# Will this change to a Trainium2 kernel pass its check?

The kernel runs 3 model parts in a row (siglip, confl, internlm) on the 8 cores of one Trainium2 chip. It is written with Tile and Bass and kept as a source tree under src/, which a build step joins into one file. The check builds it, runs it in the instruction-level simulator with the race detector on, and compares the outputs with a reference. The source before the change passes.

## The change

~~~diff
--- a/src/common/exchange.py
+++ b/src/common/exchange.py
@@ -58,6 +58,12 @@
     def grant_pieces(self, recv):
         for i, piece in enumerate(recv):
             self.grant(f"recv{i}", piece)
+    def mark(self):
+        sem = self._sem()
+        signal = self.cc.remote_sem_update_broadcast(sem, release=[])
+        inc = signal.ins.remote_sem_inc()
+        for _ in range(8):
+            self.cc.wait_inc(sem, inc // 8, block_collective=True)
     def claim(self, name):
         if name in self.credits:
             self.cc.wait_inc(*self.credits.pop(name), block_collective=True)
--- a/src/confl/ffn.py
+++ b/src/confl/ffn.py
@@ -14,6 +14,7 @@
     nc, s = e.nc, e.cf
     norm.center(e, x, xm, K, W, 1, s.h, s.sq[:, :, 0:W], [1, 2], {"x": src, "sq": s.sq}, AF.Silu, 5)
     arrived = e.X.centred(s.hall, s.rall, s.h, e.c.rs[:, 0:W])
+    e.X.mark()
     nc.gpsimd.tensor_scalar(s.xb[:], norm.spread(vec(s, f"b_{n}down"), W), 0.5, None, op0=OP.mult)
     nc.gpsimd.tensor_tensor(s.xb[:], s.xb[:], x, OP.add)
     return arrived
@@ -27,6 +28,7 @@
     s, b = e.cf, COL2["b_f1up"]
     f.up(e, s.hall, s.rall, K, s.f1up, FF, s.cols2[:, b : b + 4], AF.Silu, s.hid, [s.cols2])
     f.down(e, s.hid, FF, s.f1down, s.send, s.recv)
+    e.X.mark()
 def norm_second(e):
     s = e.cf
     arrived = normed(e, "f2", s.xf[:], s.xm, [s.xf, s.xm])
--- a/src/main.py
+++ b/src/main.py
@@ -10,7 +10,7 @@
 from src.siglip.config import SHARDS as SG_SHARDS
 from src.siglip.plan import ARRIVALS as SG_ARRIVALS, PLAN as SG_PLAN
 ALL = ("core_a", "core_b", "hbm")
-TRANSFERS = 40
+TRANSFERS = 47
 class Env:
     def __init__(self, tc, ins, outs):
         self.tc, self.nc, self.ins, self.outs = tc, tc.nc, ins, outs
--- a/src/schedule.py
+++ b/src/schedule.py
@@ -61,6 +61,7 @@
     cache.load_keys(e, range(9, 12))
     cf_qkv.qkv(e)
     arrived = cf_attn.attention(e)
+    e.X.mark()
     cf_proj.window(e)
     conv.bias(e)
     sg_ffn.turned(e)
--- a/src/siglip/attn.py
+++ b/src/siglip/attn.py
@@ -48,4 +48,5 @@
     }
     attn.attention(e, q, k, s.v, s.P, s.PT, s.top[:, 0:8], s.top[:, 8:16], send, DH, 0, windows, fill, tensors, (3, 7))
     e.X.scatter(s.mixr[:], s.mixs[:])
+    e.X.mark()
 
--- a/src/siglip/ffn.py
+++ b/src/siglip/ffn.py
@@ -37,6 +37,7 @@
 def down(e):
     s = e.sg
     f.down(e, s.hid, FF, s.wdown, s.send, s.recv)
+    e.X.mark()
 def total(e):
     s = e.sg
     def seed(ps, m0, size):
--- a/src/siglip/proj.py
+++ b/src/siglip/proj.py
@@ -13,5 +13,6 @@
     proj.project(e, K, W, [s.wo], s.xb, s.x1, s.xm, [0, 1, 2, 3, 4], used, recv=recv, bias=column(s, "b_v"), src=s.mixT)
     norm.center(e, s.x1, s.xm, K, W, 0, s.h, s.sq, [6, 7], {"x": [s.x1, s.xm], "sq": s.sq}, AF.Gelu_apprx_tanh, 5)
     e.X.centred(s.hall, s.rall, s.h, e.c.rs[:, 0:W])()
+    e.X.mark()
     nc.gpsimd.tensor_tensor(s.xb[:], s.x1[:], norm.spread(column(s, "b_down"), W), OP.add)
 
~~~

## Review

The change adds a method mark to src/common/exchange.py and calls it at six places, with TRANSFERS raised from 40 to 47. This look is to find how _sem, grant, claim and the transfers in src/common/exchange.py are written, and which semaphores and waits they use.

~~~text
$ cat -n src/common/exchange.py | sed -n '1,80p'
1	from concourse import mybir
2	from concourse.replica_groups import get_cc_xor_peer_info
3	class Exchange:
4	    def __init__(self, tc, cc):
5	        self.tc, self.cc, self.used, self.credits = tc, cc, 0, {}
6	    def _sem(self):
7	        self.used += 1
8	        return self.cc.sems[self.used - 1]
9	    def gather(self, every, mine, hold=False):
10	        self.sent(every, mine)(hold)
11	    def sent(self, every, mine):
12	        sem = self._sem()
13	        inc = self.cc.remote_dma_broadcast_einops(every, mine, remote_sem=sem, repeat="R p f -> S p R f")
14	        return lambda hold=False: self.cc.wait_inc(sem, inc, acquire=[every], block_collective=hold)
15	    def scatter(self, recv, send):
16	        self.scattered(recv, send)()
17	    def scattered(self, recv, send):
18	        sem = self._sem()
19	        inc = self.cc.remote_dma_broadcast_einops(
20	            recv.rearrange("p r f -> p (r f)"), send.rearrange("p s f -> p (s f)"), remote_sem=sem, rearrange="R p (S f) -> S p (R f)", sizes={"S": 8}
21	        )
22	        return lambda hold=False: self.cc.wait_inc(sem, inc, acquire=[recv], block_collective=hold)
23	    def to_first(self, *parts):
24	        sems = [self._sem() for _ in parts]
25	        for arm in self.tc.SwitchCoreId([mybir.EngineType.Pool], n=128):
26	            r = arm.logical % 8
27	            for sem, (every, mine) in zip(sems, parts):
28	                to = {s: get_cc_xor_peer_info(arm.logical - r + s, s, node_id_4=arm.node_id_4) for s in every}
29	                if r in to:
30	                    self.cc.remote_dma(
31	                        every[r], mine, remote_sem=sem, pid=to[r].peer_pid, routing_id=to[r].peer_routing_id, dma_engine_mask=to[r].peer_dma_mask
32	                    )
33	                if r == 0:
34	                    self.cc.wait_inc(sem, sum(t.peer_dma_mask.bit_count() for t in to.values()), acquire=list(every.values()))
35	    def neighbours(self, recv, send):
36	        sem = self._sem()
37	        for arm in self.tc.SwitchCoreId([mybir.EngineType.Pool], n=128):
38	            r, came = arm.logical % 8, 0
39	            for side, peer in enumerate((r - 1, r + 1)):
40	                if peer in range(8):
41	                    to, back = (get_cc_xor_peer_info(arm.logical - r + s, r ^ peer, node_id_4=arm.node_id_4) for s in (r, peer))
42	                    self.cc.remote_dma(
43	                        recv[:, 1 - side, :], send[:, side, :], remote_sem=sem, pid=to.peer_pid, routing_id=to.peer_routing_id, dma_engine_mask=to.peer_dma_mask
44	                    )
45	                    came += back.peer_dma_mask.bit_count()
46	                else:
47	                    self.tc.nc.gpsimd.memset(recv[:, side, :], 0.0)
48	            self.cc.wait_inc(sem, came, acquire=[recv])
49	    def on_first(self, queue, body):
50	        engines = {"sync": [mybir.EngineType.SP], "scalar": [mybir.EngineType.Activation, mybir.EngineType.SP]}[queue]
51	        for arm in self.tc.SwitchCoreId(engines, n=128):
52	            if arm.logical % 8 == 0:
53	                body()
54	    def grant(self, name, *buffers):
55	        sem = self._sem()
56	        signal = self.cc.remote_sem_update_broadcast(sem, release=[b[:] for b in buffers])
57	        self.credits[name] = (sem, signal.ins.remote_sem_inc())
58	    def grant_pieces(self, recv):
59	        for i, piece in enumerate(recv):
60	            self.grant(f"recv{i}", piece)
61	    def claim(self, name):
62	        if name in self.credits:
63	            self.cc.wait_inc(*self.credits.pop(name), block_collective=True)
64	    def centred(self, halls, rall, h, rs):
65	        self.claim("hall")
66	        for every, mine in zip(halls, h):
67	            self.gather(every[:], mine[:].rearrange("p k t -> p (k t)"))
68	        return self.sent(rall[:], rs)
~~~

The diff shows that mark takes a fresh semaphore from self.cc.sems, broadcasts to it with an empty release list, and then waits eight times for inc // 8. In the printed lines grant signals and records the whole inc, and claim waits for it once. This look is to find where the library defines wait_inc, remote_sem_update_broadcast and remote_sem_inc.

~~~text
$ grep -rnE 'def wait_inc|def remote_sem_update_broadcast|def remote_sem_inc|def remote_dma_broadcast_einops|block_collective' lib/concourse
(library or docs, not printed)
~~~

The first lines left open where self.cc.sems is created and how many semaphores it holds. This look is to find each use of TRANSFERS, of Exchange and of the sems in src/, and each caller of the exchange methods through e.X.

~~~text
$ grep -rnE 'TRANSFERS|Exchange|e\.X\.|\.X\b|\.sems|\.cc\b' src
src/main.py:3:from src.common.exchange import Exchange
src/main.py:13:TRANSFERS = 40
src/main.py:35:        with tc.collective(replica_groups=[list(range(8))], shared_outs=e.arrivals(), sems=TRANSFERS) as cc:
src/main.py:36:            e.X = Exchange(tc, cc)
src/main.py:38:            assert e.X.used == TRANSFERS, e.X.used
src/internlm/attn.py:26:        after(nc.vector.tensor_reduce(mx, turned, axis=AX.X, op=OP.max))
src/internlm/attn.py:92:    e.X.gather(s.mall[:], s.mixT[:])
src/internlm/qkv.py:84:        dv(nc.vector.tensor_reduce(new, s.t1[:, 0:2, :], axis=AX.X, op=OP.add))
src/internlm/out.py:16:    e.X.on_first("scalar", lambda: e.nc.scalar.dma_start(out=e.outs[1][384:512, :], in_=e.il.rowsz[:]))
src/internlm/out.py:28:    e.X.to_first(proj.gathered(e.y[1], e.cf.yn[:]), ({r: s.yall[:, r, :] for r in range(1, 8)}, s.yall[:, 0, :]))
src/internlm/out.py:30:    e.X.on_first("sync", lambda: e.nc.sync.dma_start(out=e.outs[2][:, :], in_=e.il.yall[:].rearrange("p r f -> p (r f)")))
src/common/proj.py:73:    e.X.on_first(queue, body)
src/common/proj.py:76:    e.X.on_first(queue, lambda: getattr(e.nc, queue).dma_start(out=out[64:n, :], in_=y[64:n, :]))
src/common/attn.py:28:        nc.vector.tensor_reduce(nm[:, i : i + 1], scores(i), axis=AX.X, op=OP.max, negate=True).then_inc(mx, 1)
src/common/ffn.py:29:    e.X.grant("hall", *halls, rs)
src/common/ffn.py:63:        e.X.claim(f"recv{i}")
src/common/ffn.py:64:        e.X.scatter(recv[i][:], piece[:])
src/common/exchange.py:3:class Exchange:
src/common/exchange.py:5:        self.tc, self.cc, self.used, self.credits = tc, cc, 0, {}
src/common/exchange.py:8:        return self.cc.sems[self.used - 1]
src/common/exchange.py:13:        inc = self.cc.remote_dma_broadcast_einops(every, mine, remote_sem=sem, repeat="R p f -> S p R f")
src/common/exchange.py:14:        return lambda hold=False: self.cc.wait_inc(sem, inc, acquire=[every], block_collective=hold)
src/common/exchange.py:19:        inc = self.cc.remote_dma_broadcast_einops(
src/common/exchange.py:22:        return lambda hold=False: self.cc.wait_inc(sem, inc, acquire=[recv], block_collective=hold)
src/common/exchange.py:30:                    self.cc.remote_dma(
src/common/exchange.py:34:                    self.cc.wait_inc(sem, sum(t.peer_dma_mask.bit_count() for t in to.values()), acquire=list(every.values()))
src/common/exchange.py:42:                    self.cc.remote_dma(
src/common/exchange.py:48:            self.cc.wait_inc(sem, came, acquire=[recv])
src/common/exchange.py:56:        signal = self.cc.remote_sem_update_broadcast(sem, release=[b[:] for b in buffers])
src/common/exchange.py:63:            self.cc.wait_inc(*self.credits.pop(name), block_collective=True)
src/confl/last.py:72:    e.X.scatter(s.recvz[:], s.sendz[:])
src/confl/last.py:101:        self.e.X.claim(f"recv{self.i}")
src/confl/last.py:102:        self.e.X.scatter(self.e.cf.recv[self.i][:], self.e.cf.send[self.i][:])
src/confl/last.py:163:    e.X.gather(s.zall[:], s.yz[:].rearrange("p m t -> p (m t)"), hold=True)
src/confl/attn.py:35:    return e.X.scattered(s.mixr[:], s.mixs[:])
src/confl/ffn.py:16:    arrived = e.X.centred(s.hall, s.rall, s.h, e.c.rs[:, 0:W])
src/confl/ffn.py:39:    e.X.grant_pieces(s.recv)
src/confl/ffn.py:40:    e.X.scatter(s.recvx[:], s.xs[:])
src/confl/qkv.py:11:    e.X.neighbours(*(x[:].rearrange("p s k t -> p s (k t)") for x in (s.halo, s.hs)))
src/confl/qkv.py:20:    e.X.centred(s.hall, s.rall, s.h, e.c.rs[:, 0:W])()
(45 lines in all)
~~~

In lib/concourse/tile.py, wait_inc is defined at line 727 and remote_sem_update_broadcast at line 1256; TRANSFERS passes to tc.collective at src/main.py line 35, and line 38 asserts the used count; how often the six new call lines are traced is not yet counted. What does wait_inc do with its value?

~~~text
$ cat -n lib/concourse/tile.py | sed -n '725,804p'
(library or docs, not printed)
~~~

The search pointed to lib/concourse/tile.py line 1256 for remote_sem_update_broadcast; the searched lines showed only its name. How does it treat an empty release list, and does it wait for anything before it signals?

~~~text
$ cat -n lib/concourse/tile.py | sed -n '1225,1304p'
(library or docs, not printed)
~~~

The search pointed to lib/concourse/tile.py lines 607 to 716 for the tokens and for executed waits; those hits were fragments. What do these lines say about which waits Pool executes?

~~~text
$ cat -n lib/concourse/tile.py | sed -n '595,674p'
(library or docs, not printed)
~~~

The lines show that wait_inc announces an expected gain on a slot, that a wait with block_collective=True executes on Pool, and that the token keeps the collective's ready signal, transfers and wait markers in traced order on the Pool queue; an empty release list names no buffer for the signal to release. The size of the ring of collective semaphores is not yet shown. Where does the library set the ring's size, and where does it refuse a count of sems that is too large?

~~~text
$ grep -rnE 'ring of collective|collective_sem|num_collective|NUM_COLLECTIVE|COLLECTIVE_SEM|len\(self\.sems\)|sems: int' lib/concourse
(library or docs, not printed)
~~~

The ring is capped by NUM_COLLECTIVE_SEM_LANES, whose value those lines did not show, and lib/concourse/tile.py line 2042 compares sems with it. The rule for a partial wait is still to be found. What do lines 2328 to 2407 of tile.py say of the slots and their counts?

~~~text
$ cat -n lib/concourse/tile.py | sed -n '2328,2407p'
(library or docs, not printed)
~~~

The lines at 2361 to 2363 of tile.py ask for a separate slot for each set of transfers that is awaited on its own, since a count does not separate a second transfer by one peer from a first by another, and no cap on the ring stood in 2328 to 2407. The rules of the kernels in the library may show partial waits on a slot; none was read so far. Do the library's own kernels or notes wait for a part of a count on one slot, or warn against it?

~~~text
$ grep -rnE 'wait_inc\(.*//|inc // |// 8|(race|races) (detector|report)|unordered increments|peer'"'"'s (second|first) transfer|count cannot tell|indistinguish|part of the (count|increments)|detector (refuses|reports|flags|raises)' lib/concourse
(library or docs, not printed)
~~~

The search pointed to lib/concourse/kernels/custom_comms/integration.py line 438, where a detector's refusal of a signal is described. What condition does that comment give for a signal or a wait to be refused?

~~~text
$ cat -n lib/concourse/kernels/custom_comms/integration.py | sed -n '405,464p'
(library or docs, not printed)
~~~

Lines 435 to 439 concern the semaphores of a group entry: unless what follows the hook holds each core in the section until its whole group is through, the detector refuses the next signal on them as unordered with the round. The marks must number seven to match TRANSFERS under the assertion at src/main.py line 38; they are still uncounted. How often does src/confl/ffn.py call normed?

~~~text
$ cat -n src/confl/ffn.py | sed -n '1,60p'
1	from concourse import mybir
2	from src.common import ffn as f
3	from src.common import fold, norm
4	from src.confl.config import COL, COL2, FF, K, W
5	OP, AF = mybir.AluOpType, mybir.ActivationFunctionType
6	def vec(s, name, n=8):
7	    return s.cols[:, COL[name] : COL[name] + n]
8	def prepare(e, n, up, bank, on_act=()):
9	    s, b = e.cf, COL2[f"b_{n}up"]
10	    bias = s.cols2[:, b : b + 4]
11	    c = COL["b_" + n]
12	    fold.fold(e, up, K, [(0, FF, bias, 1.0, bias)], vec(s, "g_" + n), s.b16[:, c : c + 8], bank, {"b16": s.b16, "gain": s.cols, "out": s.cols2}, on_act)
13	def normed(e, n, x, xm, src):
14	    nc, s = e.nc, e.cf
15	    norm.center(e, x, xm, K, W, 1, s.h, s.sq[:, :, 0:W], [1, 2], {"x": src, "sq": s.sq}, AF.Silu, 5)
16	    arrived = e.X.centred(s.hall, s.rall, s.h, e.c.rs[:, 0:W])
17	    nc.gpsimd.tensor_scalar(s.xb[:], norm.spread(vec(s, f"b_{n}down"), W), 0.5, None, op0=OP.mult)
18	    nc.gpsimd.tensor_tensor(s.xb[:], s.xb[:], x, OP.add)
19	    return arrived
20	def total(e):
21	    s = e.cf
22	    f.total(e, s.recv, 0.5, s.xb, [s.xm, s.xf], [s.xb])
23	def norm_first(e):
24	    y = e.sg.yT
25	    normed(e, "f1", y[:, 0:8, :], y[:, 0:8, :], [y])()
26	def first(e):
27	    s, b = e.cf, COL2["b_f1up"]
28	    f.up(e, s.hall, s.rall, K, s.f1up, FF, s.cols2[:, b : b + 4], AF.Silu, s.hid, [s.cols2])
29	    f.down(e, s.hid, FF, s.f1down, s.send, s.recv)
30	def norm_second(e):
31	    s = e.cf
32	    arrived = normed(e, "f2", s.xf[:], s.xm, [s.xf, s.xm])
33	    e.nc.gpsimd.tensor_copy(s.xs[:].rearrange("p c (m j) -> p m c j", m=K), s.xb[:].rearrange("p m (c j) -> p m c j", j=8))
34	    for piece in s.send:
35	        e.nc.gpsimd.memset(piece[:, 6:8, :], 0.0)
36	    return arrived
37	def residuals(e):
38	    s = e.cf
39	    e.X.grant_pieces(s.recv)
40	    e.X.scatter(s.recvx[:], s.xs[:])
~~~

src/confl/ffn.py shows normed called for f1 and f2, so two marks there. The call counts for the siglip marks are still open. How often are attention, project, norm_second, first and the siglip functions called in src/?

~~~text
$ grep -rnE '(sg_attn|sg_proj|sg_ffn|cf_ffn|cf_attn)\.|normed\(|TileContext\(|SHARDS|alloc_semaphore' src
src/main.py:5:from src.confl.config import SHARDS as CF_SHARDS
src/main.py:7:from src.internlm.config import SHARDS as IL_SHARDS
src/main.py:10:from src.siglip.config import SHARDS as SG_SHARDS
src/main.py:29:    shards = {**SG_SHARDS, **CF_SHARDS, **IL_SHARDS}
src/schedule.py:15:    sg_ffn.bias(e)
src/schedule.py:17:    sg_attn.attention(e)
src/schedule.py:18:    sg_ffn.prepare(e)
src/schedule.py:19:    sg_proj.residual_in(e)
src/schedule.py:26:    sg_proj.project(e)
src/schedule.py:27:    sg_ffn.left(e)
src/schedule.py:34:    sg_ffn.up(e)
src/schedule.py:35:    sg_ffn.down(e)
src/schedule.py:38:    cf_ffn.prepare(e, "f1", e.cf.f1up, 5)
src/schedule.py:40:    sg_ffn.total(e)
src/schedule.py:42:    cf_ffn.norm_first(e)
src/schedule.py:49:    cf_ffn.first(e)
src/schedule.py:52:    cf_ffn.total(e)
src/schedule.py:53:    cf_qkv.normed(e)
src/schedule.py:63:    arrived = cf_attn.attention(e)
src/schedule.py:66:    sg_ffn.turned(e)
src/schedule.py:70:    sg_ffn.send(e)
src/schedule.py:73:    sg_ffn.store_own(e)
src/schedule.py:81:    arrived = cf_ffn.norm_second(e)
src/schedule.py:86:    cf_ffn.residuals(e)
src/schedule.py:88:    sg_ffn.store(e)
src/internlm/config.py:3:SHARDS = {
src/common/stream.py:5:        self.ring = {q: [tc.alloc_semaphore(f"load_{q}{i}") for i in range(n)] for q, n in RINGS.items()}
src/common/order.py:10:    return {n: tc.alloc_semaphore(n) for n in SEMS}
src/confl/config.py:5:SHARDS = {
src/confl/ffn.py:13:def normed(e, n, x, xm, src):
src/confl/ffn.py:25:    normed(e, "f1", y[:, 0:8, :], y[:, 0:8, :], [y])()
src/confl/ffn.py:32:    arrived = normed(e, "f2", s.xf[:], s.xm, [s.xf, s.xm])
src/confl/qkv.py:17:def normed(e):
src/siglip/config.py:4:SHARDS = {
src/siglip/norm_in.py:32:    def normed(t, sign):
src/siglip/norm_in.py:57:    normed(1, -1.0)
src/siglip/norm_in.py:58:    normed(0, 1.0)
src/siglip/norm_in.py:64:    normed(3, -1.0)
src/siglip/norm_in.py:65:    normed(2, 1.0)
~~~

The calls in src/schedule.py and src/confl/ffn.py give two marks in normed, one in first, one in schedule.py and three in siglip, seven in all, which fits 40 + 7 = 47. The detector's exact rule for a wait below the full count and the cap on lanes stay unread. Is the partial wait in mark reported as a semaphore race?

## Verdict

1. The change adds mark: one fresh slot, one broadcast signal with an empty release list, then eight executing waits of inc // 8 each. Before, grant and claim in src/common/exchange.py (lines 54 to 63) announced the whole inc in one wait.
2. Count: two marks in normed (f1 and f2), one in first, one in src/schedule.py and three in siglip make seven; 40 + 7 = 47 meets the assertion at src/main.py line 38. The value of the ring's cap was not found, so a refusal stays open, likely small.
3. Memory: mark names no buffer and acquires none, so no tile loses a wait through it; the data sets keep their own slots and waits.
4. Deadlock: every core calls mark at the same place, outside SwitchCoreId arms, and the token keeps the signal before its waits. The token also keeps each signal behind the collective's earlier sends, so a cycle is unlikely, though Pool's other instructions were not fully read.
5. The risk that weighs most: inc likely totals the increments of eight senders, with nothing ordering them among themselves. The first wait, for an eighth, can be met by any sender, and later increments are not ordered with that wait. tile.py lines 2361 to 2363 say that a slot's count does not separate a second transfer by one peer from a first by another, and integration.py lines 435 to 439 speak of a later signal on a group entry's semaphores; neither speaks of a partial wait. The rule itself was not read, so this stays open, and a semaphore race is the likely outcome.

Forecast: semaphore race.

## The check

~~~text
tile_stack_siglip_confl_internlm.py: 37 modules, 2139 lines
E   concourse.bass_interp.WorkerRaceCondition: Worker process crashed during simulation: 5 (exit code 1), 6 (exit code 1)
E   Worker 5 raised bass_rust.SemaphoreRace: core 5 (I-954) increments semaphore 138:collective_1_88 from 2 to 4 and is ordered neither after Pool (I-956)'s wait for it >= 2 nor after core 4 (I-954) (incremented it to 2), which that wait counted: on hardware it may land first and be what that wait saw instead.
E   (The other workers' errors are in this exception's `raised`, and on stderr.)
1 failed
~~~

## Finding the cause

The run answered the question: SemaphoreRace is raised, because Pool's wait for semaphore 138 >= 2 may count the increment of either of two senders. The library's exact rule was not read before. Does one wait for the whole increment, in place of the eight partial ones, let the kernel pass?

The message says that the increment by core 5 takes semaphore 138:collective_1_88 from 2 to 4 and is ordered neither after Pool's wait for it >= 2 nor after the increment by core 4, which that wait counted. In src/common/exchange.py, the new method mark broadcasts one signal and then calls wait_inc eight times with inc // 8. The first wait is for 2, which fits one sender's share. Nothing orders the senders' signals among themselves, so the signal of core 5 may land first and meet the wait in place of that of core 4. The loop in mark set it off. A single wait for the whole inc, as in claim, needs every announced increment and leaves no choice among senders.

~~~diff
--- a/src/common/exchange.py
+++ b/src/common/exchange.py
@@ -62,8 +62,7 @@
         sem = self._sem()
         signal = self.cc.remote_sem_update_broadcast(sem, release=[])
         inc = signal.ins.remote_sem_inc()
-        for _ in range(8):
-            self.cc.wait_inc(sem, inc // 8, block_collective=True)
+        self.cc.wait_inc(sem, inc, block_collective=True)
     def claim(self, name):
         if name in self.credits:
             self.cc.wait_inc(*self.credits.pop(name), block_collective=True)
~~~

The check likely passes: each mark then waits once for the full count on a slot of its own, so no partial count is left for the detector to reject. The build reached the simulator with 47 slots. A later race or a deadlock at another mark is the remaining risk.

~~~text
tile_stack_siglip_confl_internlm.py: 37 modules, 2138 lines
Relative error of output 0 in the simulator: 3.686e-03
Relative error of output 1 in the simulator: 5.297e-03
Relative error of output 2 in the simulator: 6.355e-03
1 passed
~~~

## Why

In src/common/exchange.py, mark as first written broadcasts one signal on a fresh slot and then waits eight times, each time for inc // 8. The run of the change raised SemaphoreRace: core 5's increment takes semaphore 138:collective_1_88 from 2 to 4 and is ordered neither after Pool's wait for >= 2 nor after core 4's increment, which that wait counted, so it may be what the wait saw instead. The patch changed only the eight waits into one for the whole inc, and the check passed.

In these runs, splitting the wait for a broadcast signal into eight partial blocking waits failed, while one blocking wait for the signal's whole inc held, in claim and in the patched mark.

Read before the verdict: src/common/exchange.py:1-80, lib/concourse/tile.py:725-804, lib/concourse/tile.py:1225-1304, lib/concourse/tile.py:595-674, lib/concourse/tile.py:2328-2407, lib/concourse/kernels/custom_comms/integration.py:405-464, src/confl/ffn.py:1-60.
